# Will this change to a Trainium2 kernel pass its check?

The kernel runs 3 model parts in a row (eva02, sana, gemma270) on the 8 cores of one Trainium2 chip. It is written with Tile and Bass and kept as a source tree under src/, which a build step joins into one file. The check builds it, runs it in the instruction-level simulator with the race detector on, and compares the outputs with a reference. The source before the change passes.

## The change

~~~diff
--- a/src/common/consts.py
+++ b/src/common/consts.py
@@ -18,11 +18,13 @@
         self.landed = tc.alloc_semaphore("tables")
     def load(self, queue):
         queue.dma_start(out=self.full[:], in_=self.nc.inline_tensor(tables(), name="tables")[:, :, :]).then_inc(self.landed, 16)
-    def make(self, s):
+    def start(self, s):
         nc = self.nc
         for v, ap in self.eps.items():
             nc.vector.memset(ap, v)
         nc.vector.memset(self.half[:, 2, :], 1.0)
+    def cast(self, s):
+        nc = self.nc
         s.dve.wait_dma(self.landed, 16)
         s.uses(self.full, self.half, self.small)
         return s.dve.sig(nc.vector.tensor_copy(self.half[:, 0:2, :], self.full[:]))
--- a/src/common/env.py
+++ b/src/common/env.py
@@ -10,13 +10,14 @@
         self.tc, self.arena, self.ins, self.nc = tc, arena, ins, tc.nc
         self.lanes, self.stream, self.consts = Lanes(tc), Stream(tc, arena), Consts(tc, arena)
         e, s, g = (lambda n: ins["eva02_" + n]), (lambda n: ins["sana_" + n]), (lambda n: ins["gemma270_" + n])
-        self.vec_n = Vectors(tc, arena, "vec_n", 3392, [("e_" + n, e(n)) for n in ("g_a", "b_a")])
-        self.vec_a = Vectors(tc, arena, "vec_a", 1856, [("e_" + n, e(n)) for n in ("g_m", "b_m", "g_hid", "b_hid", "b_q", "b_k", "b_v")]
+        self.vec_n = Vectors(tc, arena, "vec_n", 3392, [("e_" + n, e(n)) for n in ("g_a", "b_a", "b_q", "b_k", "b_v")])
+        self.vec_a = Vectors(tc, arena, "vec_a", 1856, [("e_" + n, e(n)) for n in ("g_m", "b_m", "g_hid", "b_hid")]
                              + [("g_" + n, g(n)) for n in ("g_a", "g_a2", "g_m", "g_m2", "g_qn", "g_kn")] + [("g_" + n, g(n)[0, :]) for n in ("cos", "sin")])
         self.vec_b = Vectors(tc, arena, "vec_b", 2624, [("s_" + n, s(n)) for n in ("g_a", "b_a", "g_m", "b_m", "b_q", "b_mup")])
         self.rows = RowBias(tc, arena, "rows", "rows", 0, 2496, [
             ("e_b_down", 0, 0, e("b_down")), ("s_b_mdown", 0, 1344, s("b_mdown")), ("e_b_up", 32, 0, e("b_up")), ("s_b_v", 32, 1344, s("b_v")),
             ("e_b_o", 64, 0, e("b_o")), ("s_b_o", 64, 1344, s("b_o")), ("e_b_gate", 96, 0, e("b_gate")), ("s_b_k", 96, 1344, s("b_k"))])
+        self.expanded = None
         self.sems, self.norms = {}, {n: scratch(arena, n, 4160 + 256 * i) for i, n in enumerate(NORMS)}
     def sem(self, name):
         if name not in self.sems:
--- a/src/common/lanes.py
+++ b/src/common/lanes.py
@@ -28,7 +28,7 @@
     def close(self):
         for tensor, given in self.late:
             if not given():
-                self.all.append(tensor)
+                self.hold(self.pe, self.pe.n, tensor)
         lanes = [x for x in (self.pe, self.act, self.dve, self.pool) if x.n]
         for x in lanes:
             self.hold(x, x.n, *self.all)
--- a/src/common/stream.py
+++ b/src/common/stream.py
@@ -45,7 +45,7 @@
                 self.nc.sync.dma_start(out=pick(view), in_=src).then_inc(self.filled[n % SLOTS], 16)
                 self.level[n % SLOTS] += 16
             self.target[n] = self.level[n % SLOTS]
-            s.uses(self.slot(n))
+            s.hold(s.pe, max(s.pe.n, 1), self.slot(n))
             self.issued += 1
     def peek(self, n):
         return self.view(n)
--- a/src/eva02/attention.py
+++ b/src/eva02/attention.py
@@ -57,8 +57,9 @@
     warm(7, 2)
     mix.divide(0, 2, end, on_act=False)
     end = mix.chunk(1, 3, rows, between=lambda r: warm(7, 4) if r == 1 else None)
+    warm(0, 8)
     for i in range(2):
-        s.hold(*mix.s_read[i][0], env.arena.pairs[i])
+        s.hold_all([mix.s_read[i][0], (s.pe, s.pe.n)], env.arena.pairs[i])
     mix.divide(1, 3, end, on_act=True)
     names = ("a0", "a1", "a2", "a3", "b0", "b1", "b2", "b3", "w_gain", "bias", "raw", "trig", "turn_a", "turn_b", "qk", "val", "probs", "m_row", "max_part", "max_neg", "max_t", "recip", "mix")
     s.uses(*(t[n] for n in names), env.consts.half)
--- a/src/eva02/hidden.py
+++ b/src/eva02/hidden.py
@@ -35,6 +35,7 @@
     par = turned(env, s, t, 1, m[1], ready[1], [4, 5], [], (s.act, s.dve))
     par.pair(0)
     par.pair(1)
+    spin(nc, s, ar, 6, env.consts.ident, t["h2T"][:].rearrange("p a b -> p (a b)")[:, 0:512], 3, [])
     own = turned(env, s, t, 0, m[0], ready[0], [6, 7], [], (s.act, s.dve))
     loads, last = [], {}
     for k in range(11):
--- a/src/eva02/layer.py
+++ b/src/eva02/layer.py
@@ -6,8 +6,6 @@
         own_norm.run(env, s, t, g)
     for i in range(4):
         ex.to_partner(f"h{i}", t[f"b{i}"][:], t[f"a{i}"][:])
-    with section("e_tables") as s:
-        own_norm.tables(env, s, t)
     with section("e_attention") as s:
         attention.run(env, s, t)
     ex.swap("mix", t["own"][:], t["mix"][:])
--- a/src/eva02/mlp_in.py
+++ b/src/eva02/mlp_in.py
@@ -5,6 +5,7 @@
     nc, ar, c = env.nc, env.arena, env.consts
     env.rows.wait(s)
     s.pe.wait_dma(env.sem("x_own"), 16)
+    env.vec_a.transpose(s, c.ident, 0, 7)
     env.vec_b.transpose(s, c.ident, 0, 6)
     for ch in range(2):
         c5 = slice(ch * 512, ch * 512 + 512)
@@ -24,9 +25,11 @@
     for n, _ in loads:
         env.stream.give(s, n, p)
     norm.finish()
-    spin(nc, s, ar, 2, env.consts.ident, t["own"][:].rearrange("p a b -> p (a b)")[:, 0:512], 6, [])
+    spin(nc, s, ar, 2, env.consts.ident, t["own"][:].rearrange("p a b -> p (a b)")[:, 0:512], 8, [])
     return norm
 def second_norm(env, s, t, norm):
+    s.act.wait(s.dve, env.vec_a.ready)
+    s.dve.wait(s.dve, env.vec_a.ready)
     nc, ar, xh, v, pair = env.nc, env.arena, t["xh_m"], env.vec_a, env.arena.pairs[0]
     q = [norm.apply(xh[:, i * 256:i * 256 + 256], pair[:, i * 256:i * 256 + 256]) for i in range(4)]
     tiles = [(xh[:, k * 128:k * 128 + 128], q[k // 2], v("e_g_m", k), v("e_b_m", k), t["h2T"][:, k, :]) for k in range(8)]
--- a/src/eva02/own_norm.py
+++ b/src/eva02/own_norm.py
@@ -4,18 +4,21 @@
 from src.common.warm import spin
 def loads(env, s, t, g):
     nc, c = env.nc, env.consts
+    x = lambda q, i: q.dma_start(out=t["x4"][:, i], in_=g("x")[i * 128:i * 128 + 128, :]).then_inc(env.sem(f"x{i}"), 16)
     nc.scalar.preload_act_table_set("abs_reciprocal_sqrt_and_small")
-    for i in range(4):
-        (nc.sync, nc.scalar)[i % 2].dma_start(out=t["x4"][:, i], in_=g("x")[i * 128:i * 128 + 128, :]).then_inc(env.sem(f"x{i}"), 16)
+    x(nc.sync, 0)
     c.load(nc.scalar)
+    x(nc.scalar, 1)
     env.vec_n.load(s, nc.scalar, False)
     env.stream.pump(s, 1)
+    x(nc.scalar, 2)
     odd = nc.scalar.partition_id() % 2
     for half in range(2):
         first = odd * 512 if half == 0 else 512 - odd * 512
         for i, n in enumerate(("cos", "sin")):
             src = g(n)[bass.ds(first, 512), :].rearrange("(t p) c -> p t c", p=128)
             nc.scalar.dma_start(out=t["angles"][:, i, half * 4:half * 4 + 4], in_=src).then_inc(env.sem("angles"), 16)
+    x(nc.sync, 3)
     pid = nc.sync.partition_id()
     nc.sync.dma_start(out=t["x_own"][:], in_=g("x")[bass.ds(pid // 2 * 128, 128), :]).then_inc(env.sem("x_own"), 16)
     env.vec_a.load(s, nc.sync, True)
@@ -24,22 +27,19 @@
 def run(env, s, t, g):
     nc, ar, c = env.nc, env.arena, env.consts
     loads(env, s, t, g)
-    ready = c.make(s)
-    sent, read, xh_read = {}, {}, {}
-    for i in range(4):
-        x, xh = t["x4"][:, i], t["xh"][:, i % 2]
-        norm = RowNorm(env, s, ("e_a", "e_a2")[i % 2], 1e-6)
+    c.start(s)
+    norms, xh_read = {}, {}
+    def statistics(i):
+        norms[i] = RowNorm(env, s, ("e_a", "e_a2")[i % 2], 1e-6)
         s.dve.wait_dma(env.sem(f"x{i}"), 16)
-        norm.chunk(x[:, 0:512])
-        norm.chunk(x[:, 512:1024])
-        norm.finish()
-        if i == 0:
-            env.vec_n.transpose(s, c.ident, ready, 7)
-            weights(env, s, t)
+        for h in range(2):
+            norms[i].chunk(t["x4"][:, i, h * 512:h * 512 + 512])
+        norms[i].finish()
+    def turn(i):
+        xh = t["xh"][:, i % 2]
         if i > 1:
             s.dve.wait(s.pe, xh_read[i - 2])
-        n = norm.apply(xh, x)
-        s.pe.wait(*n)
+        s.pe.wait(*norms[i].apply(xh, t["x4"][:, i]))
         for k in range(8):
             v = nc.tensor.transpose(ar.bank16(i)[:, k * 128:k * 128 + 128], xh[:, k * 128:k * 128 + 128], c.ident)
         xh_read[i] = s.pe.sig(v)
@@ -47,7 +47,22 @@
         a = s.act.sig(nc.scalar.copy(t[f"a{i}"][:].rearrange("p k c -> p (k c)"), ar.bank16(i)))
         s.hold(s.act, a, t[f"a{i}"], ar.pairs[i // 2])
     expand(env, s, t)
-    s.uses(t["x4"], t["xh"], t["x_own"], t["w_gain"], t["bias"], env.rows.tile, t["angles"], t["expand"], ar.pairs[3])
+    statistics(0)
+    ready = c.cast(s)
+    env.vec_n.transpose(s, c.ident, ready, 7)
+    weights(env, s, t)
+    statistics(1)
+    turn(0)
+    statistics(2)
+    turn(1)
+    statistics(3)
+    table(env, s, t, 0)
+    turn(2)
+    table(env, s, t, 1)
+    turn(3)
+    nc.scalar.preload_act_table_set("natural_log_exp_and_others")
+    spin(nc, s, ar, 6, c.ident, t["expand"][:, 0, 0:512], 8, [])
+    s.uses(t["x4"], t["xh"], t["x_own"], t["w_gain"], t["bias"], env.rows.tile, t["angles"], t["expand"], t["trig"], ar.pairs[3], ar.pairs[2])
 def weights(env, s, t):
     nc, ar, v, w = env.nc, env.arena, env.vec_n, env.stream.peek(0)
     s.dve.wait(s.dve, v.ready)
@@ -59,10 +74,10 @@
             x = nc.tensor.matmul(ar.bank(6)[:, i:i + 1], w[:, i, k, :], t["bias16"][:, k:k + 1], start=k == 0, stop=k == 7)
     p = s.pe.sig(x)
     s.dve.wait(s.pe, p)
-    s.dve.sig(nc.vector.tensor_copy(t["bias"][:], ar.bank(6)[:, 0:3]))
+    s.dve.sig(nc.vector.tensor_tensor(out=t["bias"][:], in0=ar.bank(6)[:, 0:3], in1=v.cols[:, 16:19], op=ADD))
     s.pool.wait_dma(*env.stream.landed(0))
     s.pool.wait(s.dve, v.ready)
-    for i in range(3):
+    for i in (1, 0, 2):
         s.pool.sig(nc.gpsimd.tensor_tensor(out=t["w_gain"][:, i], in0=w[:, i], in1=v.cols[:, 0:8].unsqueeze(2).to_broadcast([128, 8, 128]), op=MULT))
     s.uses(t["bias16"], env.stream.slot(0))
 def expand(env, s, t):
@@ -71,21 +86,12 @@
     ex = t["expand"][:].rearrange("p i (t h j two) -> p i t h j two", t=8, h=2, j=32)
     for i in range(2):
         for h in range(2):
-            s.pool.sig(nc.gpsimd.tensor_copy(ex[:, i, :, h], t["angles"][:, i].unsqueeze(3).to_broadcast([128, 8, 32, 2])))
-def tables(env, s, t):
+            env.expanded = s.pool.sig(nc.gpsimd.tensor_copy(ex[:, i, :, h], t["angles"][:, i].unsqueeze(3).to_broadcast([128, 8, 32, 2])))
+def table(env, s, t, i):
     nc, ar, c = env.nc, env.arena, env.consts
-    for i in range(2):
-        for k in range(8):
-            v = nc.tensor.transpose(ar.bank16(4 + i)[:, k * 128:k * 128 + 128], t["expand"][:, i, k * 128:k * 128 + 128], c.ident)
-        p = s.pe.sig(v)
-        s.act.wait(s.pe, p)
-        a = s.act.sig(nc.scalar.copy(t["trig"][:, i], ar.bank16(4 + i)))
-    s.hold(s.act, a, ar.pairs[2])
-    n = env.vec_a.transpose(s, c.ident, 0, 7)
-    s.dve.wait(s.dve, n)
-    v = env.vec_a
-    s.dve.sig(nc.vector.tensor_tensor(out=t["bias"][:], in0=t["bias"][:], in1=v.cols[:, v.col["e_b_q"]:v.col["e_b_q"] + 3], op=ADD))
-    nc.scalar.preload_act_table_set("natural_log_exp_and_others")
-    spin(nc, s, ar, 6, c.ident, t["expand"][:, 0, 0:512], 4, [])
-    s.uses(t["expand"], t["trig"], t["bias"], c.half, ar.pairs[3])
+    s.pe.wait(s.pool, env.expanded)
+    for k in range(8):
+        v = nc.tensor.transpose(ar.bank16(4 + i)[:, k * 128:k * 128 + 128], t["expand"][:, i, k * 128:k * 128 + 128], c.ident)
+    s.act.wait(s.pe, s.pe.sig(v))
+    s.act.sig(nc.scalar.copy(t["trig"][:, i], ar.bank16(4 + i)))
 
~~~

## Review

The change reorders the first section of the eva02 layer, moves the vector b_q, b_k, b_v to vec_n and alters the holds in lanes.py and stream.py. What do the lines of own_norm.py before the change order between the engines, and which semaphores do its loads increment?

~~~text
$ cat -n src/eva02/own_norm.py | sed -n '1,80p'
1	import concourse.bass as bass
2	from src.common.norm import RowNorm
3	from src.common.ops import ADD, MULT
4	from src.common.warm import spin
5	def loads(env, s, t, g):
6	    nc, c = env.nc, env.consts
7	    nc.scalar.preload_act_table_set("abs_reciprocal_sqrt_and_small")
8	    for i in range(4):
9	        (nc.sync, nc.scalar)[i % 2].dma_start(out=t["x4"][:, i], in_=g("x")[i * 128:i * 128 + 128, :]).then_inc(env.sem(f"x{i}"), 16)
10	    c.load(nc.scalar)
11	    env.vec_n.load(s, nc.scalar, False)
12	    env.stream.pump(s, 1)
13	    odd = nc.scalar.partition_id() % 2
14	    for half in range(2):
15	        first = odd * 512 if half == 0 else 512 - odd * 512
16	        for i, n in enumerate(("cos", "sin")):
17	            src = g(n)[bass.ds(first, 512), :].rearrange("(t p) c -> p t c", p=128)
18	            nc.scalar.dma_start(out=t["angles"][:, i, half * 4:half * 4 + 4], in_=src).then_inc(env.sem("angles"), 16)
19	    pid = nc.sync.partition_id()
20	    nc.sync.dma_start(out=t["x_own"][:], in_=g("x")[bass.ds(pid // 2 * 128, 128), :]).then_inc(env.sem("x_own"), 16)
21	    env.vec_a.load(s, nc.sync, True)
22	    env.rows.load(nc.sync)
23	    env.vec_b.load(s, nc.sync, True)
24	def run(env, s, t, g):
25	    nc, ar, c = env.nc, env.arena, env.consts
26	    loads(env, s, t, g)
27	    ready = c.make(s)
28	    sent, read, xh_read = {}, {}, {}
29	    for i in range(4):
30	        x, xh = t["x4"][:, i], t["xh"][:, i % 2]
31	        norm = RowNorm(env, s, ("e_a", "e_a2")[i % 2], 1e-6)
32	        s.dve.wait_dma(env.sem(f"x{i}"), 16)
33	        norm.chunk(x[:, 0:512])
34	        norm.chunk(x[:, 512:1024])
35	        norm.finish()
36	        if i == 0:
37	            env.vec_n.transpose(s, c.ident, ready, 7)
38	            weights(env, s, t)
39	        if i > 1:
40	            s.dve.wait(s.pe, xh_read[i - 2])
41	        n = norm.apply(xh, x)
42	        s.pe.wait(*n)
43	        for k in range(8):
44	            v = nc.tensor.transpose(ar.bank16(i)[:, k * 128:k * 128 + 128], xh[:, k * 128:k * 128 + 128], c.ident)
45	        xh_read[i] = s.pe.sig(v)
46	        s.act.wait(s.pe, xh_read[i])
47	        a = s.act.sig(nc.scalar.copy(t[f"a{i}"][:].rearrange("p k c -> p (k c)"), ar.bank16(i)))
48	        s.hold(s.act, a, t[f"a{i}"], ar.pairs[i // 2])
49	    expand(env, s, t)
50	    s.uses(t["x4"], t["xh"], t["x_own"], t["w_gain"], t["bias"], env.rows.tile, t["angles"], t["expand"], ar.pairs[3])
51	def weights(env, s, t):
52	    nc, ar, v, w = env.nc, env.arena, env.vec_n, env.stream.peek(0)
53	    s.dve.wait(s.dve, v.ready)
54	    b16 = s.dve.sig(nc.vector.tensor_copy(t["bias16"][:], v.cols[:, 8:16]))
55	    s.pe.wait_dma(*env.stream.landed(0))
56	    s.pe.wait(s.dve, b16)
57	    for i in range(3):
58	        for k in range(8):
59	            x = nc.tensor.matmul(ar.bank(6)[:, i:i + 1], w[:, i, k, :], t["bias16"][:, k:k + 1], start=k == 0, stop=k == 7)
60	    p = s.pe.sig(x)
61	    s.dve.wait(s.pe, p)
62	    s.dve.sig(nc.vector.tensor_copy(t["bias"][:], ar.bank(6)[:, 0:3]))
63	    s.pool.wait_dma(*env.stream.landed(0))
64	    s.pool.wait(s.dve, v.ready)
65	    for i in range(3):
66	        s.pool.sig(nc.gpsimd.tensor_tensor(out=t["w_gain"][:, i], in0=w[:, i], in1=v.cols[:, 0:8].unsqueeze(2).to_broadcast([128, 8, 128]), op=MULT))
67	    s.uses(t["bias16"], env.stream.slot(0))
68	def expand(env, s, t):
69	    nc = env.nc
70	    s.pool.wait_dma(env.sem("angles"), 64)
71	    ex = t["expand"][:].rearrange("p i (t h j two) -> p i t h j two", t=8, h=2, j=32)
72	    for i in range(2):
73	        for h in range(2):
74	            s.pool.sig(nc.gpsimd.tensor_copy(ex[:, i, :, h], t["angles"][:, i].unsqueeze(3).to_broadcast([128, 8, 32, 2])))
75	def tables(env, s, t):
76	    nc, ar, c = env.nc, env.arena, env.consts
77	    for i in range(2):
78	        for k in range(8):
79	            v = nc.tensor.transpose(ar.bank16(4 + i)[:, k * 128:k * 128 + 128], t["expand"][:, i, k * 128:k * 128 + 128], c.ident)
80	        p = s.pe.sig(v)
~~~

The change swaps self.all.append for a hold on the PE at self.pe.n in close. How do hold, uses, sig, wait and close work?

~~~text
$ cat -n src/common/lanes.py | sed -n '1,48p'
1	from contextlib import contextmanager
2	class Lane:
3	    def __init__(self, eng, sem):
4	        self.eng, self.sem, self.n, self.seen = eng, sem, 0, {}
5	    def sig(self, inst):
6	        inst.then_inc(self.sem, 1)
7	        self.n += 1
8	        return self.n
9	    def wait(self, other, n):
10	        if n > self.seen.get(id(other), 0):
11	            self.seen[id(other)] = n
12	            self.eng.wait_ge(other.sem, n)
13	    def wait_dma(self, sem, n):
14	        self.eng.wait_ge(sem, n)
15	class Section:
16	    def __init__(self, nc, sems):
17	        self.pe, self.act, self.dve, self.pool = (
18	            Lane(e, s) for e, s in zip((nc.tensor, nc.scalar, nc.vector, nc.gpsimd), sems)
19	        )
20	        self.done, self.all, self.late, self.norm_read = {}, [], [], {}
21	    def hold(self, lane, n, *tensors):
22	        self.done.setdefault((lane.sem, n), []).extend(t[:] for t in tensors)
23	    def hold_all(self, waits, *tensors):
24	        for w in waits:
25	            self.hold(*w, *tensors)
26	    def uses(self, *tensors):
27	        self.all.extend(tensors)
28	    def close(self):
29	        for tensor, given in self.late:
30	            if not given():
31	                self.all.append(tensor)
32	        lanes = [x for x in (self.pe, self.act, self.dve, self.pool) if x.n]
33	        for x in lanes:
34	            self.hold(x, x.n, *self.all)
35	        return self.done
36	class Lanes:
37	    def __init__(self, tc):
38	        self.tc = tc
39	        self.sets = [[tc.alloc_semaphore(f"{e}{i}") for e in ("pe", "act", "dve", "pool")] for i in range(2)]
40	        self.turn = 0
41	    @contextmanager
42	    def section(self, name):
43	        s = Section(self.tc.nc, self.sets[self.turn])
44	        self.turn ^= 1
45	        done = {}
46	        with self.tc.tile_critical(name=name, done=done):
47	            yield s
48	            done.update(s.close())
~~~

The change replaces s.uses of a slot by a hold on the PE at max(s.pe.n, 1). How do pump, give, landed and peek pair slots with semaphores and with releases?

~~~text
$ cat -n src/common/stream.py | sed -n '1,73p'
1	from src.common.arena import BF16, SLOTS, SLOT
2	class Load:
3	    def __init__(self, shape, parts):
4	        self.shape, self.parts = shape, parts
5	class Stream:
6	    def __init__(self, tc, arena):
7	        self.nc, self.arena = tc.nc, arena
8	        self.filled = [tc.alloc_semaphore(f"filled{i}") for i in range(SLOTS)]
9	        self.level = [0] * SLOTS
10	        self.slots = [arena.place(f"slot{i}", [128, SLOT // 2], BF16, "ring", i * SLOT) for i in range(SLOTS)]
11	        self.fences = {}
12	        self.loads, self.issued, self.taken, self.credit, self.target = [], 0, 0, {}, {}
13	    def add(self, loads):
14	        self.loads += loads
15	    def fence(self, name):
16	        self.fences[name] = len(self.loads)
17	    def lift(self, name, s, lane, count):
18	        del self.fences[name]
19	        self.pump(s, after=(lane, count))
20	    def slot(self, n):
21	        return self.slots[n % SLOTS]
22	    def view(self, n):
23	        shape = self.loads[n].shape
24	        size = 1
25	        for d in shape:
26	            size *= d
27	        flat = self.slot(n)[:, 0:size]
28	        if len(shape) == 1:
29	            return flat
30	        names = " ".join("abc"[:len(shape)])
31	        return flat.rearrange(f"p ({names}) -> p {names}", **dict(zip("abc", shape)))
32	    def pump(self, s, upto=None, after=None):
33	        if after:
34	            self.nc.sync.wait_ge(after[0].sem, after[1])
35	        while self.issued < min([upto or len(self.loads), len(self.loads), *self.fences.values()]):
36	            n = self.issued
37	            if n >= SLOTS:
38	                if n - SLOTS not in self.credit:
39	                    return
40	                lane, count = self.credit[n - SLOTS]
41	                if lane is not None:
42	                    self.nc.sync.wait_ge(lane.sem, count)
43	            view = self.view(n)
44	            for pick, src in self.loads[n].parts:
45	                self.nc.sync.dma_start(out=pick(view), in_=src).then_inc(self.filled[n % SLOTS], 16)
46	                self.level[n % SLOTS] += 16
47	            self.target[n] = self.level[n % SLOTS]
48	            s.uses(self.slot(n))
49	            self.issued += 1
50	    def peek(self, n):
51	        return self.view(n)
52	    def landed(self, n):
53	        return self.filled[n % SLOTS], self.target[n]
54	    def take(self, s):
55	        n = self.taken
56	        self.taken += 1
57	        s.pe.wait_dma(self.filled[n % SLOTS], self.target[n])
58	        s.late.append((self.slot(n), lambda: n in self.credit))
59	        return n, self.view(n)
60	    def give(self, s, n, count):
61	        self.credit[n] = (s.pe, count)
62	        s.hold(s.pe, count, self.slot(n))
63	        self.pump(s)
64	    def settle(self):
65	        self.credit = {n: (None, 0) for n in self.credit}
66	def by_rows(src, k0, k1, pick=lambda v: v, cols=None, step=1):
67	    src = src[:, :] if cols is None else src[:, cols]
68	    out = []
69	    for k in range(k0, k1, step):
70	        n = min(step, k1 - k)
71	        part = src[k * 128:(k + n) * 128, :].rearrange("(k p) c -> p k c", k=n)
72	        out.append((lambda v, a=k - k0, b=k - k0 + n: pick(v)[:, a:b], part))
73	    return out
~~~

stream.py 32 to 49 put each slot in s.uses so every active lane's last count released it. The change moves b_q, b_k, b_v to vec_n, a Vectors object, and reads v.cols[:, 16:19] of it. How does vectors.py lay out columns, load, and transpose, and what does transpose wait for and write?

~~~text
$ cat -n src/common/vectors.py | sed -n '1,34p'
1	from src.common.ops import BF16, F32
2	class Vectors:
3	    def __init__(self, tc, arena, name, at, entries):
4	        self.nc, self.arena, self.entries, self.col, n = tc.nc, arena, entries, {}, 0
5	        for key, vec in entries:
6	            self.col[key] = n
7	            n += -(-vec.shape[0] // 128)
8	        self.n = n
9	        self.rows = arena.place(name + "_rows", [128, 128], BF16, "consts", at + 512)
10	        self.cols = arena.place(name + "_cols", [128, 128], F32, "consts", at)
11	        self.landed, self.total = tc.alloc_semaphore(name), 0
12	    def load(self, s, queue, clear):
13	        if clear:
14	            queue.wait_ge(s.dve.sem, s.dve.sig(self.nc.vector.memset(self.rows[:], 0.0)))
15	        s.uses(self.rows)
16	        for key, vec in self.entries:
17	            at, full = self.col[key], vec.shape[0] // 128
18	            if full:
19	                queue.dma_start(out=self.rows[at:at + full, :], in_=vec[0:full * 128].rearrange("(k p) -> k p", p=128)).then_inc(self.landed, 16)
20	                self.total += 16
21	            if vec.shape[0] % 128:
22	                queue.dma_start(out=self.rows[at + full:at + full + 1, 0:vec.shape[0] % 128], in_=vec[full * 128:].unsqueeze(0)).then_inc(self.landed, 16)
23	                self.total += 16
24	    def transpose(self, s, ident, ready, bank):
25	        s.pe.wait_dma(self.landed, self.total)
26	        s.pe.wait(s.dve, max(ready, s.dve.n))
27	        ps = self.arena.bank16(bank)[:, 0:self.n]
28	        n = s.pe.sig(self.nc.tensor.transpose(ps, self.rows[0:self.n, :], ident[0:self.n, 0:self.n]))
29	        s.dve.wait(s.pe, n)
30	        s.uses(self.rows, self.cols)
31	        self.ready = s.dve.sig(self.nc.vector.tensor_copy(self.cols[:, 0:self.n], ps))
32	        return self.ready
33	    def __call__(self, key, k=0):
34	        return self.cols[:, self.col[key] + k:self.col[key] + k + 1]
~~~

vectors.py 24 to 32 wait for landed and the vector lane. The change adds env.expanded and widens vec_n in env.py from two vectors to five. Which offsets do vec_n, vec_a, vec_b, rows and the norm scratch tiles have?

~~~text
$ cat -n src/common/env.py | sed -n '1,24p'
1	from src.common.consts import Consts
2	from src.common.lanes import Lanes
3	from src.common.norm import scratch
4	from src.common.rowbias import RowBias
5	from src.common.stream import Stream
6	from src.common.vectors import Vectors
7	NORMS = ("e_a", "e_a2", "e_m", "e_h", "e_p", "s_a", "s_m")
8	class Env:
9	    def __init__(self, tc, arena, ins):
10	        self.tc, self.arena, self.ins, self.nc = tc, arena, ins, tc.nc
11	        self.lanes, self.stream, self.consts = Lanes(tc), Stream(tc, arena), Consts(tc, arena)
12	        e, s, g = (lambda n: ins["eva02_" + n]), (lambda n: ins["sana_" + n]), (lambda n: ins["gemma270_" + n])
13	        self.vec_n = Vectors(tc, arena, "vec_n", 3392, [("e_" + n, e(n)) for n in ("g_a", "b_a")])
14	        self.vec_a = Vectors(tc, arena, "vec_a", 1856, [("e_" + n, e(n)) for n in ("g_m", "b_m", "g_hid", "b_hid", "b_q", "b_k", "b_v")]
15	                             + [("g_" + n, g(n)) for n in ("g_a", "g_a2", "g_m", "g_m2", "g_qn", "g_kn")] + [("g_" + n, g(n)[0, :]) for n in ("cos", "sin")])
16	        self.vec_b = Vectors(tc, arena, "vec_b", 2624, [("s_" + n, s(n)) for n in ("g_a", "b_a", "g_m", "b_m", "b_q", "b_mup")])
17	        self.rows = RowBias(tc, arena, "rows", "rows", 0, 2496, [
18	            ("e_b_down", 0, 0, e("b_down")), ("s_b_mdown", 0, 1344, s("b_mdown")), ("e_b_up", 32, 0, e("b_up")), ("s_b_v", 32, 1344, s("b_v")),
19	            ("e_b_o", 64, 0, e("b_o")), ("s_b_o", 64, 1344, s("b_o")), ("e_b_gate", 96, 0, e("b_gate")), ("s_b_k", 96, 1344, s("b_k"))])
20	        self.sems, self.norms = {}, {n: scratch(arena, n, 4160 + 256 * i) for i, n in enumerate(NORMS)}
21	    def sem(self, name):
22	        if name not in self.sems:
23	            self.sems[name] = self.tc.alloc_semaphore(name)
24	        return self.sems[name]
~~~

env.py 13 and 20 place vec_n below 4160. own_norm.py 31 to 47 use RowNorm with two alternating scratch names and apply, whose engines decide the xh and eps orders. Which engines do chunk, finish and apply run on, and which waits do they carry?

~~~text
$ cat -n src/common/norm.py | sed -n '1,28p'
1	from src.common.ops import F32, FN, MULT, SUB
2	def scratch(arena, name, at):
3	    p = lambda n, w, o: arena.place(f"{name}_{n}", [128, w], F32, "consts", at + o)
4	    return {"st": p("st", 36, 0), "mv": p("mv", 2, 160), "rs": p("rs", 1, 192)}
5	class RowNorm:
6	    def __init__(self, env, s, site, eps):
7	        self.site = site
8	        self.nc, self.s, self.m, self.eps, self.n = env.tc.nc, s, env.norms[site], env.consts.eps[eps], 0
9	        s.uses(*self.m.values(), env.consts.small)
10	    def chunk(self, src, *ready):
11	        i, self.n = self.n, self.n + 1
12	        for w in ready:
13	            self.s.dve.wait(*w)
14	        if i == 0 and self.s.norm_read.get(self.site):
15	            self.s.dve.wait(*self.s.norm_read[self.site])
16	        self.last = self.s.dve.sig(self.nc.vector.bn_stats(out=self.m["st"][:, 6 * i:6 * i + 6], in_=src))
17	        return self.last
18	    def finish(self):
19	        nc, s, m = self.nc, self.s, self.m
20	        s.dve.wait(s.dve, self.last)
21	        a = s.dve.sig(nc.vector.bn_aggr(out=m["mv"][:], in_=m["st"][:, 0:6 * self.n]))
22	        s.act.wait(s.dve, a)
23	        self.ready = s.act.sig(nc.scalar.activation(out=m["rs"][:], in_=m["mv"][:, 1:2], func=FN.Abs_reciprocal_sqrt, bias=self.eps, scale=1.0))
24	    def apply(self, out, src):
25	        s, m = self.s, self.m
26	        s.dve.wait(s.act, self.ready)
27	        s.norm_read[self.site] = (s.act, self.ready)
28	        return s.dve, s.dve.sig(self.nc.vector.tensor_scalar(out=out, in0=src, scalar1=m["mv"][:, 0:1], scalar2=m["rs"][:, 0:1], op0=SUB, op1=MULT))
~~~

norm.py puts chunk and apply on the vector engine. The change adds warm(0, 8) before the pair holds in attention.py and drops the e_tables section before it. What does the attention section wait for, and which banks does warm write?

~~~text
$ cat -n src/eva02/attention.py | sed -n '1,64p'
1	from src.common.warm import spin
2	from src.eva02.mixing import Mixing
3	from src.eva02.project import K, Q, V, Projections
4	from src.eva02.scores import Maxima
5	from src.gemma270 import cache
6	def run(env, s, t):
7	    pr, mx, mix = Projections(env, s, t), Maxima(env, s, t), Mixing(env, s, t)
8	    warm = lambda bank, n: spin(env.nc, s, env.arena, bank, env.consts.ident, t["raw"][:, K, 0:512], n, [])
9	    pr.finish((K, 0))
10	    pr.finish((Q, 0))
11	    pr.turn((K, 0))
12	    pr.finish((K, 1))
13	    pr.turn((Q, 0))
14	    env.stream.pump(s, 14, after=(s.pe, pr.last))
15	    pr.matmuls((V, 0), range(6))
16	    pr.turn((K, 1))
17	    pr.finish((V, 0), range(6, 8))
18	    pr.matmuls((Q, 1), range(4))
19	    for u in ((K, 0), (K, 1), (Q, 0)):
20	        s.pe.wait(*pr.turned[u])
21	    mx.unit(0, 0, 0, [pr.read[K, 1]])
22	    mx.unit(0, 1, 1, [pr.read[V, 0], pr.read[Q, 0]])
23	    pr.finish((Q, 1), range(4, 8))
24	    mx.unit(1, 0, 0)
25	    pr.matmuls((V, 1), range(4))
26	    pr.turn((Q, 1), on_pool=True)
27	    mx.unit(1, 1, 1)
28	    pr.finish((V, 1), range(4, 8))
29	    env.stream.give(s, pr.load, pr.last)
30	    cache.load_values(env, s, t, s.pe, pr.last)
31	    mx.unit(2, 0, 0)
32	    pr.values(0, 6, pr.free[6])
33	    mx.unit(2, 1, 1)
34	    pr.values(1, 4, [pr.read[V, 1], pr.read[Q, 1]])
35	    s.pe.wait(*pr.free[7][0])
36	    mx.unit(3, 0, 0)
37	    warm(7, 3)
38	    mx.unit(3, 1, 1)
39	    warm(7, 8)
40	    mx.read[3] = [pr.read["val", 0]]
41	    s.pe.wait(*pr.turned[Q, 1])
42	    mx.prepare(0)
43	    rows = mx.rows(0, 6)
44	    mix.open(0, mx.read[0] + mx.read[1])
45	    warm(7, 2)
46	    s.pe.wait(*pr.read["val", 1])
47	    def between(r):
48	        if r == 1:
49	            warm(4, 4)
50	        mx.unit(4 + r // 2, r % 2, 3)
51	    end = mix.chunk(0, 2, rows, between)
52	    mx.prepare(1)
53	    s.pe.wait(*mix.s_read[0][0])
54	    warm(0, 6)
55	    rows = mx.rows(1, 6)
56	    mix.open(1, [])
57	    warm(7, 2)
58	    mix.divide(0, 2, end, on_act=False)
59	    end = mix.chunk(1, 3, rows, between=lambda r: warm(7, 4) if r == 1 else None)
60	    for i in range(2):
61	        s.hold(*mix.s_read[i][0], env.arena.pairs[i])
62	    mix.divide(1, 3, end, on_act=True)
63	    names = ("a0", "a1", "a2", "a3", "b0", "b1", "b2", "b3", "w_gain", "bias", "raw", "trig", "turn_a", "turn_b", "qk", "val", "probs", "m_row", "max_part", "max_neg", "max_t", "recip", "mix")
64	    s.uses(*(t[n] for n in names), env.consts.half)
~~~

The change calls spin in e_norm, mlp_in and hidden with new counts and an empty last argument. Does spin in warm.py wait for anything, signal on the PE lane, or hold the bank it writes?

~~~text
$ cat -n src/common/warm.py | sed -n '1,7p'
1	def spin(nc, s, arena, bank, lhsT, rhs, n, ready):
2	    for w in ready:
3	        s.pe.wait(*w)
4	    width = rhs.shape[-1]
5	    for _ in range(n):
6	        v = nc.tensor.matmul(arena.bank(bank)[:, 0:width], lhsT, rhs, start=True, stop=True)
7	    return s.pe.sig(v)
~~~

warm.py 7 signals the PE lane. attention.py holds env.arena.pairs at mix.s_read, and mixing.py defines those reads. Which banks do chunk and divide write and read, and which count does s_read keep for each pair?

~~~text
$ cat -n src/eva02/mixing.py | sed -n '1,77p'
1	import concourse.bass as bass
2	from src.common.ops import FN, MULT
3	ROWS = [slice(0, 64), slice(64, 128)]
4	PROBS = 6
5	class Mixing:
6	    def __init__(self, env, s, t):
7	        self.s, self.t, self.nc, self.ar, self.c = s, t, env.nc, env.arena, env.consts
8	        self.odd = env.nc.vector.partition_id() % 2
9	        self.n, self.s_read, self.p_read, self.rec_read = 0, [[], []], [None] * PROBS, []
10	    def open(self, ch, waits):
11	        for w in waits:
12	            self.s.pe.wait(*w)
13	        self.ahead = [self._dots(ch, r) for r in range(2)]
14	    def chunk(self, ch, out_pair, waits, between=None):
15	        for w in waits:
16	            self.s.pe.wait(*w)
17	        exps = []
18	        for r in range(9):
19	            if r < 8:
20	                exps.append(self._scores(ch, r))
21	                if between:
22	                    between(r)
23	            if r > 0:
24	                self._products(r - 1, out_pair, exps[r - 1])
25	        return self.s.pe.n
26	    def _dots(self, ch, r):
27	        k, c5 = self.n % 2, slice(ch * 512, ch * 512 + 512)
28	        self.n += 1
29	        for w in self.s_read[k]:
30	            self.s.pe.wait(*w)
31	        for h in range(2):
32	            qk = self.t["qk"]
33	            self.nc.tensor.matmul(self.ar.pairs[k][:, h * 512:h * 512 + 512], qk[ROWS[h], 1, r * 128:r * 128 + 128], qk[ROWS[h], 0, c5], start=True, stop=False)
34	        return k, (self.n - 1) % PROBS
35	    def _scores(self, ch, r):
36	        nc, s, t = self.nc, self.s, self.t
37	        k, slot = self.ahead[r] if r < 2 else self._dots(ch, r)
38	        c5 = slice(ch * 512, ch * 512 + 512)
39	        for h in range(2):
40	            one = slice(h * 64, h * 64 + 1)
41	            v = nc.tensor.matmul(self.ar.pairs[k][:, h * 512:h * 512 + 512], self.c.ones[one, :], t["m_row"][one, c5], start=False, stop=True)
42	        p = s.pe.sig(v)
43	        if self.p_read[slot]:
44	            s.act.wait(*self.p_read[slot])
45	        s.act.wait(s.pe, p)
46	        a = s.act.sig(nc.scalar.activation(out=t["probs"][:, slot].rearrange("p h c -> p (h c)"), in_=self.ar.pairs[k][:, :], func=FN.Exp, scale=0.125))
47	        self.s_read[k] = [(s.act, a)]
48	        return slot, a
49	    def _products(self, r, out_pair, exp):
50	        nc, s, t = self.nc, self.s, self.t
51	        slot, a = exp
52	        s.pe.wait(s.act, a)
53	        for b in range(2):
54	            for h in range(2):
55	                lhs = self.c.ones[:, 0:64] if b else t["val"][:, r, h * 64:h * 64 + 64]
56	                v = nc.tensor.matmul(self.ar.pairs[out_pair][ROWS[h], b * 512:b * 512 + 512], lhs, t["probs"][:, slot, h, :], start=r == 0, stop=r == 7)
57	        self.p_read[slot] = (s.pe, s.pe.sig(v))
58	    def divide(self, ch, out_pair, ready, on_act):
59	        nc, s, t, rec = self.nc, self.s, self.t, self.t["recip"]
60	        o = self.ar.pairs[out_pair]
61	        if on_act:
62	            for w in self.rec_read:
63	                s.act.wait(*w)
64	            s.act.wait(s.pe, ready)
65	            a = s.act.sig(nc.scalar.activation(out=rec[:], in_=o[:, 512:1024], func=FN.Ln))
66	            s.act.wait(s.act, a)
67	            a = s.act.sig(nc.scalar.activation(out=rec[:], in_=rec[:], func=FN.Exp, scale=-1.0))
68	            s.dve.wait(s.act, a)
69	        else:
70	            s.dve.wait(s.pe, ready)
71	            a = s.dve.sig(nc.vector.reciprocal(out=rec[:], in_=o[:, 512:1024]))
72	            s.dve.wait(s.dve, a)
73	        odd = self.odd if ch == 0 else 1 - self.odd
74	        out = t["mix"][:].rearrange("p (s two) c -> p two s c", two=2)[:, bass.ds(odd, 1)]
75	        n = s.dve.sig(nc.vector.tensor_tensor(out=out, in0=o[:, 0:512].rearrange("p (o s c) -> p o s c", o=1, s=4), in1=rec[:].rearrange("p (o s c) -> p o s c", o=1, s=4), op=MULT))
76	        self.rec_read = [(s.dve, n)]
77	        s.hold(s.dve, n, o)
~~~

mixing.py 52 makes the PE wait for each exp. lanes.py 46 passes a done dictionary to tile_critical, whose meaning decides every altered hold in the change. What do the docs say of done?

~~~text
$ grep -rnE 'done=|tile_critical' docs
(library or docs, not printed)
~~~

The search pointed to 02-tile.md 118 to 160, where critical sections and done are described. How are waits, values and omitted tensors treated at the entry and exit of a section?

~~~text
$ cat -n docs/trainium-docs/programming-models/02-tile.md | sed -n '116,166p'
(library or docs, not printed)
~~~

02-tile.md 147 says that a tile under several keys needs all of them. Which stream calls stand in src/eva02?

~~~text
$ grep -rnE 'stream\.|pr\.load|self\.load' src/eva02
src/eva02/layer.py:14:    env.stream.settle()
src/eva02/layer.py:18:    env.stream.settle()
src/eva02/layer.py:22:    env.stream.settle()
src/eva02/layer.py:27:    env.stream.settle()
src/eva02/project.py:10:        self.load, _ = env.stream.take(s)
src/eva02/gate.py:9:            loads[j] = [env.stream.take(s) for _ in range(2)]
src/eva02/gate.py:19:                env.stream.give(s, loads[j][i][0], done[i])
src/eva02/attention.py:14:    env.stream.pump(s, 14, after=(s.pe, pr.last))
src/eva02/attention.py:29:    env.stream.give(s, pr.load, pr.last)
src/eva02/hidden.py:42:            loads.append(env.stream.take(s))
src/eva02/hidden.py:44:                env.stream.lift("stats", s, s.pe, s.pe.n)
src/eva02/hidden.py:74:        env.stream.give(s, n, last[1])
src/eva02/own_norm.py:12:    env.stream.pump(s, 1)
src/eva02/own_norm.py:52:    nc, ar, v, w = env.nc, env.arena, env.vec_n, env.stream.peek(0)
src/eva02/own_norm.py:55:    s.pe.wait_dma(*env.stream.landed(0))
src/eva02/own_norm.py:63:    s.pool.wait_dma(*env.stream.landed(0))
src/eva02/own_norm.py:67:    s.uses(t["bias16"], env.stream.slot(0))
src/eva02/mlp_in.py:17:    loads = [env.stream.take(s) for _ in range(3)]
src/eva02/mlp_in.py:25:        env.stream.give(s, n, p)
~~~

The lines read show no hazard; gate.py and the sana and gemma270 section bodies were not opened. Does the changed kernel pass the check?

## Verdict

1. The change merges e_tables into e_norm, reorders statistics, moves three bias vectors to vec_n, delays the vec_a transpose to e_out, and narrows slot holds to the PE.
2. xh and scratch: turn(2) and turn(3) keep the wait on xh_read. In turn(0) and turn(1), which precede statistics(2) and (3), norm.py 26 has the vector engine wait for the act reader of the same scratch.
3. Tables: the PE waits for env.expanded, the last expand count. Banks 4 and 5 (pairs[2]) and trig are in uses. The spin on bank 6 follows the wait for turn(3)'s apply, later on the vector engine than its read of bank 6.
4. Bias: g_a and b_a fill columns 0-15 (8+8), so 16:19 are q, k, v; weights waits for v.ready. vec_n rows end at 3392+512+256=4160, where the norms begin.
5. vec_a: vectors.py 25-31 wait for landed; the vec_b transpose waits past the bank 7 read. The waits of `finish` (norm.py 20 and 22), on later vector counts than vec_a.ready, guard the columns.
6. Attention: mixing.py 52 orders warm(0, 8) after the exps; warm.py 7 signals, so the new hold covers it.
7. Slots weigh most: pump once listed all lanes. The Pool's slot 0 read keeps s.uses; take waits for filled; give still holds the PE count passed to it, and all keys must be reached (02-tile.md 147). e_norm's key 1 is reached by the vec_n transpose.
8. Open: gate.py and the sana and gemma270 bodies were not read; a reader off the PE there is unlikely.

Forecast: passes.

## The check

~~~text
tile_stack_eva02_sana_gemma270.py: 42 modules, 1727 lines
Relative error of output 0 in the simulator: 4.780e-03
Relative error of output 1 in the simulator: 4.270e-03
Relative error of output 2 in the simulator: 5.753e-03
1 passed
~~~

## What the pass rests on

The changed kernel passed, with relative errors of 4.780e-03, 4.270e-03 and 5.753e-03. The removed section edge between expand and the table transposes is now replaced by one wait in table. Which lines of the changed own_norm.py carry that wait, and does another wait in e_norm order the PE behind the Pool?

~~~text
$ cat -n src/eva02/own_norm.py | sed -n '27,97p'
27	def run(env, s, t, g):
28	    nc, ar, c = env.nc, env.arena, env.consts
29	    loads(env, s, t, g)
30	    c.start(s)
31	    norms, xh_read = {}, {}
32	    def statistics(i):
33	        norms[i] = RowNorm(env, s, ("e_a", "e_a2")[i % 2], 1e-6)
34	        s.dve.wait_dma(env.sem(f"x{i}"), 16)
35	        for h in range(2):
36	            norms[i].chunk(t["x4"][:, i, h * 512:h * 512 + 512])
37	        norms[i].finish()
38	    def turn(i):
39	        xh = t["xh"][:, i % 2]
40	        if i > 1:
41	            s.dve.wait(s.pe, xh_read[i - 2])
42	        s.pe.wait(*norms[i].apply(xh, t["x4"][:, i]))
43	        for k in range(8):
44	            v = nc.tensor.transpose(ar.bank16(i)[:, k * 128:k * 128 + 128], xh[:, k * 128:k * 128 + 128], c.ident)
45	        xh_read[i] = s.pe.sig(v)
46	        s.act.wait(s.pe, xh_read[i])
47	        a = s.act.sig(nc.scalar.copy(t[f"a{i}"][:].rearrange("p k c -> p (k c)"), ar.bank16(i)))
48	        s.hold(s.act, a, t[f"a{i}"], ar.pairs[i // 2])
49	    expand(env, s, t)
50	    statistics(0)
51	    ready = c.cast(s)
52	    env.vec_n.transpose(s, c.ident, ready, 7)
53	    weights(env, s, t)
54	    statistics(1)
55	    turn(0)
56	    statistics(2)
57	    turn(1)
58	    statistics(3)
59	    table(env, s, t, 0)
60	    turn(2)
61	    table(env, s, t, 1)
62	    turn(3)
63	    nc.scalar.preload_act_table_set("natural_log_exp_and_others")
64	    spin(nc, s, ar, 6, c.ident, t["expand"][:, 0, 0:512], 8, [])
65	    s.uses(t["x4"], t["xh"], t["x_own"], t["w_gain"], t["bias"], env.rows.tile, t["angles"], t["expand"], t["trig"], ar.pairs[3], ar.pairs[2])
66	def weights(env, s, t):
67	    nc, ar, v, w = env.nc, env.arena, env.vec_n, env.stream.peek(0)
68	    s.dve.wait(s.dve, v.ready)
69	    b16 = s.dve.sig(nc.vector.tensor_copy(t["bias16"][:], v.cols[:, 8:16]))
70	    s.pe.wait_dma(*env.stream.landed(0))
71	    s.pe.wait(s.dve, b16)
72	    for i in range(3):
73	        for k in range(8):
74	            x = nc.tensor.matmul(ar.bank(6)[:, i:i + 1], w[:, i, k, :], t["bias16"][:, k:k + 1], start=k == 0, stop=k == 7)
75	    p = s.pe.sig(x)
76	    s.dve.wait(s.pe, p)
77	    s.dve.sig(nc.vector.tensor_tensor(out=t["bias"][:], in0=ar.bank(6)[:, 0:3], in1=v.cols[:, 16:19], op=ADD))
78	    s.pool.wait_dma(*env.stream.landed(0))
79	    s.pool.wait(s.dve, v.ready)
80	    for i in (1, 0, 2):
81	        s.pool.sig(nc.gpsimd.tensor_tensor(out=t["w_gain"][:, i], in0=w[:, i], in1=v.cols[:, 0:8].unsqueeze(2).to_broadcast([128, 8, 128]), op=MULT))
82	    s.uses(t["bias16"], env.stream.slot(0))
83	def expand(env, s, t):
84	    nc = env.nc
85	    s.pool.wait_dma(env.sem("angles"), 64)
86	    ex = t["expand"][:].rearrange("p i (t h j two) -> p i t h j two", t=8, h=2, j=32)
87	    for i in range(2):
88	        for h in range(2):
89	            env.expanded = s.pool.sig(nc.gpsimd.tensor_copy(ex[:, i, :, h], t["angles"][:, i].unsqueeze(3).to_broadcast([128, 8, 32, 2])))
90	def table(env, s, t, i):
91	    nc, ar, c = env.nc, env.arena, env.consts
92	    s.pe.wait(s.pool, env.expanded)
93	    for k in range(8):
94	        v = nc.tensor.transpose(ar.bank16(4 + i)[:, k * 128:k * 128 + 128], t["expand"][:, i, k * 128:k * 128 + 128], c.ident)
95	    s.act.wait(s.pe, s.pe.sig(v))
96	    s.act.sig(nc.scalar.copy(t["trig"][:, i], ar.bank16(4 + i)))
~~~

Lines 90 to 96 carry the wait on the Pool at line 92, and no other PE wait on the Pool stands in own_norm.py 27 to 96. This patch removes line 92 alone, to find out whether the table transposes depend on it and under which name the check reports the loss.

Line 92 of own_norm.py makes the PE wait for the last of the four Pool copies that fill expand (line 89). Before the change, the edge between e_norm and e_tables ordered these transposes through uses; between two instructions of one section's body Tile puts no wait of its own. The PE waits for landed(0) at line 70 and for vector counts, and these lines do not follow the Pool's copies. Without line 92 the reads at line 94 are unordered with the writes at line 89, so the race detector should report a RaceCondition on expand; if the PE runs ahead, the read could instead find unwritten bytes.

~~~diff
--- a/src/eva02/own_norm.py
+++ b/src/eva02/own_norm.py
@@ -89,7 +89,6 @@
             env.expanded = s.pool.sig(nc.gpsimd.tensor_copy(ex[:, i, :, h], t["angles"][:, i].unsqueeze(3).to_broadcast([128, 8, 32, 2])))
 def table(env, s, t, i):
     nc, ar, c = env.nc, env.arena, env.consts
-    s.pe.wait(s.pool, env.expanded)
     for k in range(8):
         v = nc.tensor.transpose(ar.bank16(4 + i)[:, k * 128:k * 128 + 128], t["expand"][:, i, k * 128:k * 128 + 128], c.ident)
     s.act.wait(s.pe, s.pe.sig(v))
~~~

The build likely succeeds and the run likely fails with a RaceCondition between the Pool's copy into expand and a PE transpose in table.

~~~text
tile_stack_eva02_sana_gemma270.py: 42 modules, 1726 lines
E   concourse.bass_interp.WorkerRaceCondition: Worker process crashed during simulation: 1 (exit code 1), 2 (exit code 1), 3 (exit code 1), 4 (exit code 1), 5 (exit code 1), 6 (exit code 1), 7 (exit code 1), 8 (exit code 1)
E   Worker 1 raised bass_rust.RaceCondition: Single-core race (core 0)
E   READ(timed_kernel/expand_140) without proper synchronization with prior op WRITE(timed_kernel/expand_140) which is Pool instruction #5, but this READ is only synchronized with Pool instructions through #4.
E   Prior Instruction I-305 :  PL TensorCopy wait:S[angles]>=64 out=[dt.bfloat16@timed_kernel/expand_140_set:[[2048, 128], [128, 8], [1, 64]]] in=[dt.bfloat16@timed_kernel/angles_141_set:[[512, 128], [1, 256], [0, 2]]]  update:S[pool0]++1 layer=timed_kernel
E   Current Instruction I-405 :  PE Matmult out=[dt.bfloat16@pair2_set:[[2048, 128], [1, 128]]] in=[dt.bfloat16@timed_kernel/tables_b_109_set:[[384, 128], [1, 128]], dt.bfloat16@timed_kernel/expand_140_set:[[2048, 128], [1, 128]]] start_tensor_calc=True stop_tensor_calc=True is_transpose=True tile_size=(128, 128) tile_position=(0, 0)  layer=timed_kernel
E   Prior WRITE AP: PhysicalAccessPattern(ap=[[2048, 128], [128, 8], [1, 64]], offset=0, dtype=dt.bfloat16, dynamic_ap_info=None, memref='timed_kernel/expand_140', memsetref='timed_kernel/expand_140_set', shape_register=None, bass_ap=None)
E   Current READ AP: PhysicalAccessPattern(ap=[[2048, 128], [1, 128]], offset=0, dtype=dt.bfloat16, dynamic_ap_info=None, memref='timed_kernel/expand_140', memsetref='timed_kernel/expand_140_set', shape_register=None, bass_ap=None)
E   Shadow view of prior WRITE:117
E   Shadow view of current READ:144
E   Prior Instruction Traceback:
E     File "test_sim_stack_eva02_sana_gemma270.py", line 1161, in test_tile_stack_eva02_sana_gemma270
E       _rtest()
E     File "test_sim_stack_eva02_sana_gemma270.py", line 867, in test_tile_stack_eva02_sana_gemma270
E       _ret = tile_stack_eva02_sana_gemma270_kernel(tc, ins, outs)
E     File "src/main.py:17, in tile_stack_eva02_sana_gemma270_kernel
E       schedule__run(common_env__Env(tc, common_arena__Arena(tc.nc, ctx), ins), outs)
E     File "src/schedule.py:34, in schedule__run
E       sana_layer__enter_section(env, t, ex, eva02_layer__run(env, t, ex))
E     File "src/eva02/layer.py:6, in eva02_layer__run
E       eva02_own_norm__run(env, s, t, g)
E     File "src/eva02/own_norm.py:49, in eva02_own_norm__run
E       eva02_own_norm__expand(env, s, t)
E     File "src/eva02/own_norm.py:89, in eva02_own_norm__expand
E       env.expanded = s.pool.sig(nc.gpsimd.tensor_copy(ex[:, i, :, h], t["angles"][:, i].unsqueeze(3).to_broadcast([128, 8, 32, 2])))
E   Current Instruction Traceback:
E     File "test_sim_stack_eva02_sana_gemma270.py", line 1161, in test_tile_stack_eva02_sana_gemma270
E       _rtest()
E     File "test_sim_stack_eva02_sana_gemma270.py", line 867, in test_tile_stack_eva02_sana_gemma270
E       _ret = tile_stack_eva02_sana_gemma270_kernel(tc, ins, outs)
E     File "src/main.py:17, in tile_stack_eva02_sana_gemma270_kernel
E       schedule__run(common_env__Env(tc, common_arena__Arena(tc.nc, ctx), ins), outs)
E     File "src/schedule.py:34, in schedule__run
E       sana_layer__enter_section(env, t, ex, eva02_layer__run(env, t, ex))
E     File "src/eva02/layer.py:6, in eva02_layer__run
E       eva02_own_norm__run(env, s, t, g)
E     File "src/eva02/own_norm.py:59, in eva02_own_norm__run
E       eva02_own_norm__table(env, s, t, 0)
E     File "src/eva02/own_norm.py:93, in eva02_own_norm__table
E       v = nc.tensor.transpose(ar.bank16(4 + i)[:, k * 128:k * 128 + 128], t["expand"][:, i, k * 128:k * 128 + 128], c.ident)
E   caused by RuntimeError: in instruction I-405: OpDebugInfo(OpDebugInfoData { op_name: None, tensorizer_id: None, filename: Some("tile_stack_eva02_sana_gemma270.py"), lineno: Some(941), bass_funcname: Some("eva02_own_norm__table"), kernel_name: Some("test_tile_stack_eva02_sana_gemma270:timed_kernel"), 
E   (The other workers' errors are in this exception's `raised`, and on stderr.)
1 failed
~~~

## Why

In the changed src/eva02/own_norm.py, table transposes expand on the PE inside the same section in which the Pool's four copies fill it. By docs/trainium-docs/programming-models/02-tile.md, Tile adds no waits of its own between the instructions of a tile_critical body, so the former edge to e_tables no longer orders the two; s.pe.wait(s.pool, env.expanded) does. With that line alone removed from the version that passed, all eight workers crashed, and worker 1 raised RaceCondition: a PE read of expand against a Pool write from line 89. The two runs isolate this wait only; the vec_a move, the bias columns and the slot holds were not isolated.

In these versions, the transposes of expand held behind a section edge with expand in uses, or behind the wait on the Pool's last copy, and raced when both were gone.

Read before the verdict: src/eva02/own_norm.py:1-80, src/common/lanes.py:1-48, src/common/stream.py:1-73, src/common/vectors.py:1-34, src/common/env.py:1-24, src/common/norm.py:1-28, src/eva02/attention.py:1-64, src/common/warm.py:1-7, src/eva02/mixing.py:1-77, docs/trainium-docs/programming-models/02-tile.md:116-166.
